# Will this change to a Trainium2 kernel pass its check?

The kernel runs 3 model parts in a row (gemma, jetmoe, whisper) on the 8 cores of one Trainium2 chip. It is written with Tile and Bass and kept as a source tree under src/, which a build step joins into one file. The check builds it, runs it in the instruction-level simulator with the race detector on, and compares the outputs with a reference. The source before the change passes.

## The change

~~~diff
--- a/src/schedule.py
+++ b/src/schedule.py
@@ -18,10 +18,12 @@
 from src.whisper.config import D as D_WHISPER
 from src.whisper.loads import load_first, load_third, second_loads
 from src.whisper.order import (
-    background, before_x, first_norm, first_residual, first_swap, mix, mlp_half as whisper_mlp, queries, scores, second_residual,
+    background, before_x, first_norm, first_residual, mix, mlp_half as whisper_mlp, queries, scores, second_residual,
     self_attention, spread_vectors,
 )
-from src.whisper.plan import open_exchange, place_first, place_late, place_middle, place_small, place_x
+from src.whisper.plan import (
+    open_exchange, open_first_exchange, place_first, place_late, place_middle, place_small, place_x,
+)
 def early_pieces(j, end, after=None):
     first = len(j.ring.slots)
     add_slots(j, end)
@@ -98,6 +100,7 @@
         hand_on(j, i)
     last_products(j, second_loads(w))
     place_small(w)
+    open_first_exchange(w)
     first_norm(w, banks)
     last_rows(j)
     load_third(w)
@@ -106,7 +109,6 @@
     collect_first(j)
     background(w)
 def whisper(j, w):
-    first_swap(w)
     self_attention(w, lambda: last_sums(j))
     end(j)
     place_late(w)
--- a/src/whisper/order.py
+++ b/src/whisper/order.py
@@ -38,13 +38,12 @@
     project_qkv(k, 1)
     out()
     evacuate_qk(k)
+    swap_c(k)
     project_qkv(k, 2)
     evacuate_v(k)
-def first_swap(k):
-    swap_c(k)
-    k.bg.run("T00 T01")
 def self_attention(k, meanwhile):
     run = k.bg.run
+    run("T00 T01")
     self_transposes(k)
     self_scores(k, 0)
     self_scores(k, 1)
@@ -56,29 +55,31 @@
     k.warm(1, 0)
     self_mix_o(k)
     gather_mix_o(k)
+    run("T20")
     self_transposes_c(k)
     self_scores(k, 2)
-    meanwhile()
+    run("T21")
     self_softmax(k, 2)
-    run("k_bias K00 K01 T20")
+    run("T30")
     self_mix_transpose(k, (2,))
     k.warm(1, 4)
     self_mix_c(k)
     gather_mix_c(k)
+    meanwhile()
     row_tables(k)
     clear_middle_head(k)
-    run("K10 K11 T21")
+    run("k_bias K00 K01 K10 K11 T31")
     k.stream.behind(k.middle[0], k.last)
 def first_residual(k):
     run = k.bg.run
     run("M0 own K20")
     k.res1 = residual(k, "residual", k.xb, 4, 0, "res1")
-    o_projection(k, lambda: run("K21 T30"), lambda: run("T31"))
+    o_projection(k, lambda: run("K21"), lambda: run("K30"))
     k.stream.behind(k.middle[1], k.sums_sent)
 def queries(k):
     bg = k.bg
-    bg.run("norms K30")
-    bg.run("T40 K31")
+    bg.run("norms K31")
+    bg.run("T40")
     fold_cq(k)
     bg.loads += k.late
     bg.run("T41 M2")
--- a/src/whisper/plan.py
+++ b/src/whisper/plan.py
@@ -62,6 +62,9 @@
     k.sel = m.tile("small", "sel", [120, 2, P])
     k.tok = m.tile("small", "tok", [120, 2, T])
     k.tokC = m.tile("small", "tokC", [120, TC])
+    k.qkc_in = m.tile("small", "qkc_in", [T, 2, 32])
+def open_first_exchange(k):
+    k.ex_first = k.net.open([k.qkc_in], sends=1, lanes=1)
 def place_late(k):
     m = k.map
     k.PT = m.tile("late1", "PT", [P, 12, 240])
@@ -89,7 +92,6 @@
     k.kcr = m.tile("kv", "kcr", [P, HF])
     k.vr = m.tile("kv", "vr", [P, NF, 192])
     k.vo = m.tile("kv", "vo", [P, NF, P])
-    k.qkc_in = m.tile("land", "qkc_in", [T, 2, 32])
     k.cqc = m.tile("land", "cqc", [T, 64])
     k.MO = m.tile("land", "MO", [P, N_CORES, T])
     k.MC = m.tile("land", "MC", [P, 2, T])
@@ -99,6 +101,6 @@
     k.ST1, k.ST2 = (m.tile("land", n, [T, N_CORES, 2], F32) for n in ("ST1", "ST2"))
     k.Y3 = m.tile("land", "Y3", [P, NK * T])
     k.OUT = m.tile("land", "OUT", [T, N_CORES, CW])
-    k.landing = [k.qkc_in, k.cqc, k.MO, k.MC, k.X1, k.kx, k.kcr, k.vr, k.vo, k.CO, k.CM, k.X2, k.ST1, k.ST2, k.Y3]
-    k.ex = k.net.open([*k.landing, k.OUT], sends=19, lanes=1, ledger=True)
+    k.landing = [k.cqc, k.MO, k.MC, k.X1, k.kx, k.kcr, k.vr, k.vo, k.CO, k.CM, k.X2, k.ST1, k.ST2, k.Y3]
+    k.ex = k.net.open([*k.landing, k.OUT], sends=18, lanes=1, ledger=True)
 
--- a/src/whisper/self_attn.py
+++ b/src/whisper/self_attn.py
@@ -58,5 +58,5 @@
     def moves(par):
         at = (128, 0)[par]
         return [(1, [(k.qkc_in[:, n, :], k.qk[:, n, at : at + 32])]) for n in range(2)]
-    k.ex.swap(moves).wait()
+    k.ex_first.swap(moves).wait()
 
~~~

## Review

The diff moves qkc_in from the land region to the small region and gives its swap an exchange of its own, ex_first. Where in src/ are qkc_in, the open calls, the small and land regions and the swap named?

~~~text
$ grep -rnE 'qkc_in|\.open\(|open_exchange|\"small\"|\"land\"|def swap|\.swap\(|place_small|\.landing' src
src/jetmoe/order.py:14:from src.jetmoe.plan import open_exchange, place_early, place_experts, place_routed, place_send, place_start
src/jetmoe/order.py:87:    open_exchange(k, *hand_over)
src/jetmoe/plan.py:66:def open_exchange(k, *hand_over):
src/jetmoe/plan.py:68:    k.ex = k.net.open(landing, sends=3 + 2 * len(BATCHES) + len(hand_over) * 2, lanes=7)
src/whisper/cross_attn.py:107:def swap_cq(k):
src/whisper/cross_kv.py:77:def swap_k(k, lo, hi):
src/whisper/cross_kv.py:84:    k.ex.swap(moves).wait()
src/whisper/cross_kv.py:85:def swap_v(k, lo, hi):
src/whisper/cross_kv.py:92:    k.ex.swap(moves).wait()
src/whisper/order.py:142:    look_back(k.nc, [*k.landing, k.hid, k.y3])
src/whisper/plan.py:52:def place_small(k):
src/whisper/plan.py:54:    k.hT = m.tile("small", "hT", [P, NK, T])
src/whisper/plan.py:55:    k.sP = m.tile("small", "sP", [T, 3, T])
src/whisper/plan.py:56:    k.qkT = m.tile("small", "qkT", [P, 2, T])
src/whisper/plan.py:57:    k.qkcT = m.tile("small", "qkcT", [64, 2, T])
src/whisper/plan.py:58:    k.sPT = [m.tile("small", f"sPT{n}", [T, 2 - n, T]) for n in range(2)]
src/whisper/plan.py:59:    k.mixO = m.tile("small", "mixO", [P, T])
src/whisper/plan.py:60:    k.mixC = m.tile("small", "mixC", [32, T])
src/whisper/plan.py:61:    k.s_mx, k.s_nm, k.s_sum, k.s_rl = (m.tile("small", "s_" + n, [T, 3], F32) for n in ("mx", "nm", "sum", "rl"))
src/whisper/plan.py:62:    k.sel = m.tile("small", "sel", [120, 2, P])
src/whisper/plan.py:63:    k.tok = m.tile("small", "tok", [120, 2, T])
src/whisper/plan.py:64:    k.tokC = m.tile("small", "tokC", [120, TC])
src/whisper/plan.py:86:def open_exchange(k):
src/whisper/plan.py:92:    k.qkc_in = m.tile("land", "qkc_in", [T, 2, 32])
src/whisper/plan.py:93:    k.cqc = m.tile("land", "cqc", [T, 64])
src/whisper/plan.py:94:    k.MO = m.tile("land", "MO", [P, N_CORES, T])
src/whisper/plan.py:95:    k.MC = m.tile("land", "MC", [P, 2, T])
src/whisper/plan.py:96:    k.X1, k.X2 = (m.tile("land", n, [P, NK, T]) for n in ("X1", "X2"))
src/whisper/plan.py:97:    k.CO = m.tile("land", "CO", [P, N_CORES, T])
src/whisper/plan.py:98:    k.CM = m.tile("land", "CM", [64, N_CORES, TC])
src/whisper/plan.py:99:    k.ST1, k.ST2 = (m.tile("land", n, [T, N_CORES, 2], F32) for n in ("ST1", "ST2"))
src/whisper/plan.py:100:    k.Y3 = m.tile("land", "Y3", [P, NK * T])
src/whisper/plan.py:101:    k.OUT = m.tile("land", "OUT", [T, N_CORES, CW])
src/whisper/plan.py:102:    k.landing = [k.qkc_in, k.cqc, k.MO, k.MC, k.X1, k.kx, k.kcr, k.vr, k.vo, k.CO, k.CM, k.X2, k.ST1, k.ST2, k.Y3]
src/whisper/plan.py:103:    k.ex = k.net.open([*k.landing, k.OUT], sends=19, lanes=1, ledger=True)
src/whisper/self_attn.py:22:        moves = [(ptc[0:32, n, :], k.qk[:, n, bass.ds(k.c_at, 32)]), (ptc[32:64, n, :], k.qkc_in[:, n, :])]
src/whisper/self_attn.py:57:def swap_c(k):
src/whisper/self_attn.py:60:        return [(1, [(k.qkc_in[:, n, :], k.qk[:, n, at : at + 32])]) for n in range(2)]
src/whisper/self_attn.py:61:    k.ex.swap(moves).wait()
src/schedule.py:24:from src.whisper.plan import open_exchange, place_first, place_late, place_middle, place_small, place_x
(51 lines in all)
~~~

The grep put qkc_in at src/whisper/plan.py line 92, the one exchange open at line 103 and place_small at lines 52 to 64, with uses in self_attn.py lines 22 and 60. What does plan.py give to small and its neighbours?

~~~text
$ cat -n src/whisper/plan.py | sed -n '1,80p'
1	from src.common.arena import Space
2	from src.common.types import F32, N_CORES, P
3	from src.whisper.config import CW, D, HF, NF, NK, NM, T, TC, UP
4	def place_x(k):
5	    k.x_landing = k.map.tile("x", "x", [P, D])
6	    k.x = k.x_landing[0:T, :]
7	def place_first(k):
8	    m: Space = k.map
9	    k.w_qkv = [m.tile("load1", "w_" + n, [P, NK, CW]) for n in "qkv"]
10	    k.w_ck = [m.tile("load1", f"w_ck{n}", [P, 5, 320]) for n in range(2)]
11	    k.b_qkv = m.tile("load1", "b_qkv", [1, 3, CW])
12	    k.b_ck = m.tile("load1", "b_ck", [1, 320])
13	    k.rowsO = m.tile("load1", "rowsO", [3, CW])
14	    k.b_cq = m.tile("load1", "b_cq", [1, CW])
15	    k.mem = [m.tile("load2", f"mem{f}", [P, D]) for f in range(4)]
16	    k.b_cv = m.tile("load2", "b_cv", [1, 320])
17	    k.w_oO = m.tile("load3", "w_oO", [P, N_CORES, CW])
18	    k.w_oC = m.tile("load3", "w_oC", [P, 2, CW])
19	    k.rowsA = m.tile("load3", "rowsA", [2, D])
20	    k.rowsB = m.tile("load3", "rowsB", [4, D])
21	    k.b_qkvb = m.tile("keep", "b_qkvb", [T, 3, CW])
22	    k.lnA = m.tile("keep", "lnA", [P, NK, 2], F32)
23	    k.lnB = m.tile("keep", "lnB", [P, NK, 4])
24	    k.mask = m.tile("keep", "mask", [T, T])
25	    k.second = m.tile("keep", "second", [1, 2])
26	    k.eps = m.tile("keep", "eps", [P, 1], F32)
27	    k.QA, k.QB, k.QC = (m.tile("keep", n, [P, 120]) for n in ("QA", "QB", "QC"))
28	    k.every16 = m.tile("keep", "every16", [P, 16])
29	    k.b_ckf = m.tile("keep", "b_ckf", [P, 3], F32)
30	    k.b_cvb = m.tile("keep", "b_cvb", [P, 320])
31	    k.own = m.tile("keep", "own", [80, 2, 7], F32)
32	    k.xb = m.tile("keep", "xb", [80, 2, T], F32)
33	    k.upGB = m.tile("keep", "upGB", [P, NM, 2], F32)
34	    k.xn = m.tile("temp", "xn", [T, D])
35	    k.qk = m.tile("temp", "qk", [T, 2, CW])
36	    k.v = m.tile("temp", "v", [T, CW])
37	def place_middle(k):
38	    m = k.map
39	    k.mem += [m.tile("w_mid", f"mem{f}", [P, D]) for f in (4, 5)]
40	    k.w_cq = m.tile("w_mid", "w_cq", [P, NK, CW])
41	    k.w_cv = [m.tile("w_mid", f"w_cv{n}", [P, 5, 320]) for n in range(2)]
42	    k.w_coO = m.tile("w_mid", "w_coO", [P, N_CORES, CW])
43	    k.w_up = m.tile("w_up", "w_up", [P, NK, UP])
44	    k.w_coC = m.tile("w_up", "w_coC", [64, 4, CW])
45	    k.b_up = m.tile("w_up", "b_up", [1, UP])
46	    k.w_down = m.tile("w_down", "w_down", [P, NM, D])
47	    k.P = [m.tile(region, f"P{j}", [120, 2 * HF]) for j, region in enumerate(("w_up", "w_down"))]
48	    k.memT = m.tile("memT", "memT", [P, NK, HF])
49	    k.kn = m.tile("kv", "kn", [P, 2 * HF])
50	    k.vn = m.tile("kv", "vn", [P, NF, 320])
51	    k.kco = m.tile("kv", "kco", [P, HF])
52	def place_small(k):
53	    m = k.map
54	    k.hT = m.tile("small", "hT", [P, NK, T])
55	    k.sP = m.tile("small", "sP", [T, 3, T])
56	    k.qkT = m.tile("small", "qkT", [P, 2, T])
57	    k.qkcT = m.tile("small", "qkcT", [64, 2, T])
58	    k.sPT = [m.tile("small", f"sPT{n}", [T, 2 - n, T]) for n in range(2)]
59	    k.mixO = m.tile("small", "mixO", [P, T])
60	    k.mixC = m.tile("small", "mixC", [32, T])
61	    k.s_mx, k.s_nm, k.s_sum, k.s_rl = (m.tile("small", "s_" + n, [T, 3], F32) for n in ("mx", "nm", "sum", "rl"))
62	    k.sel = m.tile("small", "sel", [120, 2, P])
63	    k.tok = m.tile("small", "tok", [120, 2, T])
64	    k.tokC = m.tile("small", "tokC", [120, TC])
65	def place_late(k):
66	    m = k.map
67	    k.PT = m.tile("late1", "PT", [P, 12, 240])
68	    k.cq_rows = m.tile("late1", "cq_rows", [2, 2, CW])
69	    k.row_of = m.tile("late1", "row_of", [2, 2, T])
70	    k.cq_gb = m.tile("late1", "cq_gb", [T, 2, CW], F32)
71	    k.cq = m.tile("late1", "cq", [T, CW])
72	    k.c_mx, k.c_nm, k.c_rl = (m.tile("late1", n, [120, 2], F32) for n in ("c_mx", "c_nm", "c_rl"))
73	    k.c_sum = m.tile("late1", "c_sum", [120, 3], F32)
74	    k.c_R = m.tile("late1", "c_R", [120, 2, T])
75	    k.c_RC = m.tile("late1", "c_RC", [120, TC])
76	    k.norm = m.tile("late1", "norm", [P, T + TC], F32)
77	    k.cmixO = m.tile("late1", "cmixO", [P, T])
78	    k.cmixC = m.tile("late1", "cmixC", [64, TC])
79	    k.res3 = m.tile("late1", "res3", [T, CW], F32)
80	    k.spread3 = m.tile("late2", "spread3", [P, 2, T], F32)
~~~

The grep shows schedule.py line 24 importing from src/whisper/plan.py, and the diff inserts open_first_exchange after place_small there. In which order does schedule.py run place_small, first_norm, open_exchange and the jetmoe calls around them?

~~~text
$ cat -n src/schedule.py | sed -n '26,105p'
26	    first = len(j.ring.slots)
27	    add_slots(j, end)
28	    load_ring(j, first, end, window=2, after=after)
29	def gemma(g, j):
30	    attention_half(g)
31	    place_gates(j)
32	    load_gates(j)
33	    first_units(g)
34	    other_units(g, 1)
35	    other_units(g, 2)
36	def gemma_to_jetmoe(g, j):
37	    place_output(g)
38	    j.x = in_place(g.out_all, D_JETMOE)
39	    j.pieces = weight_pieces(j.ins)
40	    place_ring(j)
41	    down_tile(g, 0)
42	    early_pieces(j, 3, g.half_product)
43	    first_part(j)
44	    early_pieces(j, EARLY)
45	    down_tile(g, 1)
46	    second_part(j)
47	    down_tile(g, 2)
48	    third_part(j)
49	    down_tile(g, 3, lambda: fourth_part(j))
50	    begin_start(j)
51	    turn_half(j, 0, 0, lambda: last_share(g))
52	    gather(j, 0)
53	    output_columns(g, 2)
54	    turn_half(j, 0, 1)
55	    gather(j, 1)
56	    turn_half(j, 1, 0)
57	    output_columns(g, 3)
58	    load_slots_in_use(j)
59	    load_flag(j)
60	    place_last_bank(j)
61	    turn_half(j, 1, 1)
62	    shared_tile(j, 0)
63	    gather(j, 2)
64	    turn_half(j, 2, 0)
65	    shared_tile(j, 1)
66	    turn_half(j, 2, 1)
67	    end_gemma(g)
68	def jetmoe(g, j, w):
69	    store_gemma(g, range(NT - 1))
70	    look_back(g.nc, [g.out_all[NT - 1]])
71	    add_slots(j, RING)
72	    load_ring(j, EARLY, RING)
73	    store_gemma(g, [NT - 1])
74	    last_tiles(j)
75	    g.map.free("rows")
76	    j.map.free("hidden")
77	    fall_back(j)
78	    j.map.free("keep", "temp")
79	    place_x(w)
80	    gate_projection(j, w.x_landing)
81	    load_ring(j, RING, None)
82	    up_projection(j)
83	def jetmoe_to_whisper(j, w):
84	    def hand_on(k, i):
85	        cols = batch_columns(i)
86	        n = min(cols.stop, D_WHISPER) - cols.start
87	        if n > 0:
88	            to_everyone(k.ex, w.x_landing, slice(cols.start, cols.start + n), k.near[i][0:OWN:TB, 0, 0:n])
89	    rows(j)
90	    place_first(w)
91	    load_first(w)
92	    w.warm = Warm(w, j.warm.zeros)
93	    before_x(w)
94	    banks = [j.bank[b] for b in j.map.banks("turned")[1]]
95	    spread_vectors(w, banks)
96	    for i in range(LAST):
97	        sum_batch(j, i)
98	        hand_on(j, i)
99	    last_products(j, second_loads(w))
100	    place_small(w)
101	    first_norm(w, banks)
102	    last_rows(j)
103	    load_third(w)
104	    place_middle(w)
105	    open_exchange(w)
~~~

plan.py lines 52 to 64 place fifteen tiles in small, and schedule.py lines 100 to 105 run place_small and first_norm before open_exchange. Hazards: a peer's write before qkc_in is free, small overlapping jetmoe memory, swap count mismatch, background order. What do first_norm, self_attention, first_residual and the start of queries run, and in which order do they name the pieces T20 to K30?

~~~text
$ cat -n src/whisper/order.py | sed -n '1,80p'
1	from src.common.order import Background, look_back
2	from src.common.spread import feature_columns
3	from src.whisper.columns import co_projection, o_projection, residual
4	from src.whisper.config import CW, NK, T
5	from src.whisper.cross_attn import (
6	    cross_mix, cross_norm, cross_out, cross_q, cross_q_tiles, cross_qc_tile, cross_scores, cross_softmax,
7	    cross_spread, cross_transpose, fold_cq, spread_cq, swap_cq,
8	)
9	from src.whisper.cross_kv import kv_units, reads, swap_k, swap_v
10	from src.whisper.layer_norm import ln1_normalize, ln1_transpose
11	from src.whisper.loads import late_loads, middle_loads
12	from src.whisper.mlp import (
13	    down, exchange_partials, final_residual, fold_up, fold_up_columns, gather_output, mlp, reduce_columns, store,
14	)
15	from src.whisper.prologue import clear_middle_head, constants, core_registers, qkv_bias, residual_columns, row_tables
16	from src.whisper.self_attn import (
17	    evacuate_qk, evacuate_v, gather_mix_c, gather_mix_o, project_qkv, self_mix_c, self_mix_o, self_mix_transpose,
18	    self_scores, self_softmax, self_transposes, self_transposes_c, swap_c,
19	)
20	def before_x(k):
21	    k.nc.scalar.preload_act_table_set("natural_log_exp_and_others")
22	    constants(k)
23	    core_registers(k)
24	def spread_vectors(k, banks):
25	    a, b = (bank[:] for bank in banks)
26	    feature_columns(k, k.rowsA, k.lnA, a[:, 0 : 2 * NK].rearrange("p (a n) -> p a n", n=2))()
27	    qkv_bias(k, b[0:T, 0 : 3 * CW].rearrange("t (n c) -> t n c", n=3))
28	def background(k):
29	    k.bg = Background(k, kv_units(k), reads)
30	    k.late = late_loads(k)
31	    k.middle = middle_loads(k)
32	def first_norm(k, banks):
33	    k.warm(6, 0)
34	    ln1_normalize(k)
35	    ln1_transpose(k, banks)
36	    out = residual_columns(k)
37	    project_qkv(k, 0)
38	    project_qkv(k, 1)
39	    out()
40	    evacuate_qk(k)
41	    project_qkv(k, 2)
42	    evacuate_v(k)
43	def first_swap(k):
44	    swap_c(k)
45	    k.bg.run("T00 T01")
46	def self_attention(k, meanwhile):
47	    run = k.bg.run
48	    self_transposes(k)
49	    self_scores(k, 0)
50	    self_scores(k, 1)
51	    run("T10 T11")
52	    k.warm(2, 0)
53	    self_softmax(k, 0)
54	    self_softmax(k, 1)
55	    self_mix_transpose(k, (0, 1))
56	    k.warm(1, 0)
57	    self_mix_o(k)
58	    gather_mix_o(k)
59	    self_transposes_c(k)
60	    self_scores(k, 2)
61	    meanwhile()
62	    self_softmax(k, 2)
63	    run("k_bias K00 K01 T20")
64	    self_mix_transpose(k, (2,))
65	    k.warm(1, 4)
66	    self_mix_c(k)
67	    gather_mix_c(k)
68	    row_tables(k)
69	    clear_middle_head(k)
70	    run("K10 K11 T21")
71	    k.stream.behind(k.middle[0], k.last)
72	def first_residual(k):
73	    run = k.bg.run
74	    run("M0 own K20")
75	    k.res1 = residual(k, "residual", k.xb, 4, 0, "res1")
76	    o_projection(k, lambda: run("K21 T30"), lambda: run("T31"))
77	    k.stream.behind(k.middle[1], k.sums_sent)
78	def queries(k):
79	    bg = k.bg
80	    bg.run("norms K30")
~~~

order.py lines 28 to 31 build Background from kv_units and reads, and lines 46 to 77 give the old order T20 after K01 and T30 after K21; the change puts T20, T21, T30 and K30 earlier, and K31 before T40. What does src/whisper/cross_kv.py, imported at line 9, make of these unit names: tiles and banks?

~~~text
$ cat -n src/whisper/cross_kv.py | sed -n '1,78p'
1	from itertools import count
2	from src.common.matmul import accumulate, affine, copy, turn
3	from src.common.types import ACT, ALU, BF16, DVE, P, ts
4	from src.whisper.config import HF, NF, NK
5	from src.whisper.prologue import vector_units
6	def transpose(k, f, half):
7	    def unit():
8	        pt = k.map.bank("memT", [P, 5, P], BF16, turn=half)
9	        k.last = turn(k.nc, k.const.ident, [(pt[:, a, :], k.mem[f][:, 5 * half + a :: NK]) for a in range(5)])
10	        dst = k.memT[:, 5 * half : 5 * half + 5, ts(f, P)]
11	        return lambda: copy(k.nc, (DVE, ACT)[half], dst, pt[:])
12	    return unit
13	def k_heads(k, f, n, bank):
14	    cell = {}
15	    dst, bias = k.kn[:, HF * n + 128 * f : HF * n + 128 * f + 128], k.b_ckf[:, n : n + 1]
16	    cols = slice(192 * n, 192 * n + 128)
17	    def multiply(half):
18	        pairs = [(k.w_ck[half][:, a, cols], k.memT[:, 5 * half + a, ts(f, P)]) for a in range(5)]
19	        k.last = accumulate(k.nc, cell["ps"][:], pairs, first=half == 0, last=half == 1)
20	    def first():
21	        cell["ps"] = bank([P, P])
22	        multiply(0)
23	    def second():
24	        multiply(1)
25	        ps = cell["ps"]
26	        if n == 0:
27	            return lambda: k.nc.vector.tensor_scalar(out=dst, in0=ps[:], scalar1=bias, scalar2=None, op0=ALU.add)
28	        return lambda: affine(k.nc, ACT, dst, ps[:], 1.0, bias)
29	    def whole():
30	        first()
31	        return second()
32	    return first, second, whole
33	def k_middle(k, f, bank):
34	    def unit():
35	        ps = bank([P, P])
36	        for a in range(NK):
37	            for b in range(2):
38	                k.nc.tensor.matmul(
39	                    ps[64 * b : 64 * b + 64, :], lhsT=k.w_ck[a // 5][:, a % 5, 128:192],
40	                    rhs=k.memT[:, a, ts(f + b, P)], start=a == 0, stop=a == NK - 1,
41	                )
42	        def out():
43	            for b in range(2):
44	                half = slice(64 * b, 64 * b + 64)
45	                affine(k.nc, ACT, k.kco[0:64, ts(f + b, P)], ps[half, :], 1.0, k.b_ckf[half, 2:3])
46	        return out
47	    return unit
48	def v_frames(k, f, bank):
49	    cell = {}
50	    def pairs(half):
51	        return [(k.memT[:, 5 * half + a, ts(f, P)], k.w_cv[half][:, a, :]) for a in range(5)]
52	    def first():
53	        cell["ps"] = bank([P, 320])
54	        k.last = accumulate(k.nc, cell["ps"][:], pairs(0), last=False)
55	    def second():
56	        ps = cell["ps"]
57	        k.last = accumulate(k.nc, ps[:], pairs(1), first=False)
58	        return lambda: k.nc.vector.tensor_tensor(out=k.vn[:, f, :], in0=ps[:], in1=k.b_cvb[:], op=ALU.add)
59	    return first, second
60	def reads(name, pending):
61	    return pending[0] == "T" and name[0] != "T" and pending[1] == name[1]
62	def kv_units(k):
63	    k.kv_banks, turns = "kv", count()
64	    def bank(shape):
65	        return k.map.bank(k.kv_banks, shape, turn=next(turns))
66	    units = vector_units(k, bank)
67	    for f in range(NF):
68	        v = v_frames(k, f, bank)
69	        for n in range(2):
70	            units[f"T{f}{n}"] = transpose(k, f, n)
71	            for part, unit in zip(("a", "b", ""), k_heads(k, f, n, bank)):
72	                units[f"K{f}{n}{part}"] = unit
73	            units[f"V{f}{n}"] = v[n]
74	        if f % 2 == 0:
75	            units[f"M{f}"] = k_middle(k, f, bank)
76	    return units
77	def swap_k(k, lo, hi):
78	    at = slice(128 * lo, 128 * hi)
~~~

cross_kv.py shows that a T unit writes a memT bank by half and defers its copy, that M units read frames f and f+1, while reads at lines 60 and 61 matches one frame digit. When are deferred copies emitted, and what does look_back do, in src/common/order.py, imported by src/whisper/order.py line 1?

~~~text
$ cat -n src/common/order.py | sed -n '1,70p'
1	from concourse import mybir
2	from src.common.types import P
3	def run(steps, count=None):
4	    while count is None or count > 0:
5	        try:
6	            next(steps)
7	        except StopIteration:
8	            return
9	        if count is not None:
10	            count -= 1
11	def start_after(tc, what, earlier, reason="keep bulk loads out of the exchange's way"):
12	    data = mybir.DependencyInfo(mybir.DependencyClass.Sync, mybir.DependencyReason.DATA)
13	    tc.add_manual_dep(what, earlier.ins.name, data, reason=reason)
14	def ignore(tc, later, earlier, reason):
15	    for one in earlier:
16	        tc.declare_no_dep(later.ins, one.ins, reason=reason)
17	def look_back(nc, tiles):
18	    nc.sync.keepalive_nop([nc.sync.lower_ap(tile[:]) for tile in tiles])
19	WIDTH = 512
20	def make_zeros(k, region):
21	    zeros = k.map.tile(region, "zeros", [P, WIDTH])
22	    k.nc.vector.memset(zeros[:], 0.0)
23	    return zeros
24	class Warm:
25	    def __init__(self, k, zeros, place=None):
26	        self.k, self.zeros = k, zeros
27	        self.place = place or (lambda bank: k.map.bank(bank, [P, WIDTH]))
28	    def __call__(self, count, bank):
29	        out, zeros = self.place(bank), self.zeros
30	        for _ in range(count):
31	            self.k.nc.tensor.matmul(out[:], zeros[:, 0:P], zeros[:], start=True, stop=True)
32	class Background:
33	    def __init__(self, k, units, needs):
34	        self.k, self.units, self.needs = k, units, needs
35	        self.evacuate, self.pending = None, ""
36	        self.loads = []
37	    def run(self, names, load=True):
38	        for name in names.split():
39	            assert not self.pending or not self.needs(name, self.pending), (name, self.pending)
40	            after = self.units.pop(name)()
41	            self.settle()
42	            self.evacuate, self.pending = after, name
43	            if self.loads and load:
44	                self.k.stream.behind([self.loads.pop(0)], self.k.last)
45	    def settle(self):
46	        if self.evacuate:
47	            self.evacuate()
48	        self.evacuate, self.pending = None, ""
~~~

Background.run emits a copy at the next unit, lines 40 to 42, so T20, T21 and T30 now stay pending over self-attention steps; the assertion at line 39 holds for the new order read so far. Where in src/common are the memT banks that cross_kv.py line 8 takes, the small region, net.open and swap?

~~~text
$ grep -rnE 'memT"|memT=|memT:|small\b|def open|def swap|def bank|sums_sent|\.bank\("|kv_banks|def moves|ledger' src/common
src/common/arena.py:33:    def bank(self, layer, bank, shape, dtype, name):
src/common/arena.py:47:    def banks(self, what):
src/common/arena.py:49:    def bank(self, what, shape, dtype=F32, turn=0):
src/common/plan.py:71:    "memT": _on("slot9", 0, 16384),
src/common/plan.py:74:    "small": _on("slot2", 0, 8192),
src/common/plan.py:131:        "memT": (0, 1),
src/common/exchange.py:26:    def open(self, outs, sends, lanes, ledger=False):
src/common/exchange.py:27:        block = Block(self, f"stream{self.opened % self.STREAMS}", outs, sends, lanes, ledger, first=not self.opened)
src/common/exchange.py:33:    def __init__(self, net, stream, outs, sends, lanes, ledger, first):
src/common/exchange.py:34:        self.net, self.nc, self.ledger = net, net.nc, ledger
src/common/exchange.py:52:        if self.ledger:
src/common/exchange.py:69:    def swap(self, moves):
src/common/exchange.py:111:        if self.ledger:
~~~

The grep points to src/common/plan.py lines 71, 74 and 131: small is 8192 bytes of slot2 and memT is given (0, 1). Which banks do the self-attention steps share with memT?

~~~text
$ cat -n src/common/plan.py | sed -n '62,141p'
62	    "x": (_end(_JETMOE, "temp"), 2560),
63	    "load1": _on("sg", 0, 18432),
64	    "load2": _on("hs_all", 0, 11264),
65	    "load3": _on("shared", 8192, 8704),
66	    "keep": _on("keep", 0, 4288),
67	    "temp": _on("temp", 0, 3584),
68	    "w_mid": _on("slot5", 0, 18432),
69	    "w_up": _on("slot7", 0, 18432),
70	    "w_down": _on("slot3", 0, 18432),
71	    "memT": _on("slot9", 0, 16384),
72	    "kv": _on("routed", 0, 16384),
73	    "land": _on("slot0", 0, 16384),
74	    "small": _on("slot2", 0, 8192),
75	    "residual": _on("early", 0, 5504),
76	    "late1": _on("rows", 0, 12288),
77	    "residual2": _on("rows", 12288, 3968),
78	    "late2": _on("arrive", 0, 8192),
79	}
80	PLAN = {"all": _ALL, "gemma": _GEMMA, "jetmoe": _JETMOE, "whisper": _WHISPER}
81	BANKS = {
82	    "gemma": {
83	        "xT": (0, 1, 6),
84	        "k": 2,
85	        "v": 3,
86	        "q": (4, 5),
87	        "rot": 7,
88	        "scores": 6,
89	        "pT": 1,
90	        "mix": 7,
91	        "g_a2": 0,
92	        "g_m2": 2,
93	        "y": (2, 3),
94	        "row_y": 1,
95	        "row_x": 7,
96	        "row_z": 0,
97	        "sum_y": 0,
98	        "sum_x": 6,
99	        "sum_z": 0,
100	        "x1T": 0,
101	        "r2": 6,
102	        "w_gate": (4, 2),
103	        "w_up": (5, 3),
104	        "w_gate_section": (0, 2, 4),
105	        "w_up_section": (1, 3, 5),
106	        "y2": (6, 7),
107	    },
108	    "jetmoe": {
109	        "route": 5,
110	        "weigh": 4,
111	        "all": tuple(range(N_BANKS)),
112	        "x_turned": (6, 0),
113	        "shared": (0, 0, 6, 0),
114	        "shared_turned": (6, 7),
115	        "shared_rows": (6, 7),
116	        "gathered": (1, 2, 3, 4, 5, 7),
117	        "dense": (1, 2, 3, 6),
118	        "cut": ({"vector": 0, "scalar": 1}, {"vector": 2, "scalar": 3}, {"vector": 4}, {"scalar": 5}),
119	        "turned": ((6, 7), (6, 7), (6, 7), (6, 7)),
120	        "sums": ({"vector": 0, "scalar": 1}, {"vector": 2, "scalar": 3}, {"vector": 2}, {"scalar": 3}),
121	    },
122	    "whisper": {
123	        "x_own": 1,
124	        "qk": 0,
125	        "v": 1,
126	        "qkT": 5,
127	        "qkcT": 7,
128	        "self_scores": (6, 5, 7),
129	        "self_pT": 6,
130	        "self_mix": 5,
131	        "memT": (0, 1),
132	        "kv": (2, 3, 4),
133	        "kv_last": (6, 7),
134	        "columns": (5, 6),
135	        "gram": 7,
136	        "cq_rows": 0,
137	        "cq_gb": 5,
138	        "cq": 7,
139	        "cqT": 7,
140	        "cqcT": 5,
141	        "cross_scores": (0, 3),
~~~

BANKS lines 131 and 132 give memT banks 0 and 1 and kv banks 2 to 4, while self_scores, self_pT, self_mix, qkT and qkcT use 5 to 7, so the pending T copies meet none of these. The grep showed src/common/exchange.py line 27 choosing a stream by opened modulo STREAMS. What does the extra open do to streams and semaphores?

~~~text
$ cat -n src/common/exchange.py | sed -n '1,80p'
1	import concourse.bass as bass
2	from concourse.kernels.custom_comms import collective
3	from src.common.topology import Topology
4	from src.common.types import ALL, ALU, POOL, as_ap
5	RING = 42
6	EVERY_PAIR = 16
7	def _dims(n):
8	    return " ".join("abcd"[:n])
9	def slots(n):
10	    return dict(repeat=f"R p {_dims(n)} -> S p R {_dims(n)}")
11	def stacked(n):
12	    return dict(repeat=f"R p {_dims(n)} -> S (R p) {_dims(n)}")
13	def dealt(n):
14	    return dict(rearrange=f"R (S p) {_dims(n)} -> S (R p) {_dims(n)}")
15	class Arrival:
16	    def __init__(self, block, slot, count, landing):
17	        self.block, self.slot, self.count, self.landing = block, slot, count, landing
18	    def wait(self):
19	        self.block.cc.wait_inc(self.slot, self.count, acquire=self.landing)
20	class Exchange:
21	    STREAMS = 4
22	    def __init__(self, tc):
23	        self.tc, self.nc = tc, tc.nc
24	        self.topology = Topology(tc)
25	        self.opened = 0
26	    def open(self, outs, sends, lanes, ledger=False):
27	        block = Block(self, f"stream{self.opened % self.STREAMS}", outs, sends, lanes, ledger, first=not self.opened)
28	        self.opened += 1
29	        return block
30	    def sum_to_owners(self, parts, mine):
31	        collective(self.tc, "ReduceScatter", ALU.add, ALL, ins=[parts], outs=[mine])
32	class Block:
33	    def __init__(self, net, stream, outs, sends, lanes, ledger, first):
34	        self.net, self.nc, self.ledger = net, net.nc, ledger
35	        n = RING if first else sends + lanes
36	        self.block = net.tc.collective(
37	            replica_groups=ALL, shared_outs=[as_ap(o) for o in outs], sems=n, stream=stream
38	        )
39	        self.cc = self.block.__enter__()
40	        slots = list(self.cc.sems)[n - sends - lanes :]
41	        self.arrivals, self.lanes = slots[:sends], slots[sends:]
42	        self.unread = []
43	        self.unread_by_root = []
44	    @property
45	    def last_send(self):
46	        return self.cc.last_trigger
47	    def _sent(self):
48	        if self.block is not None:
49	            self.block.__exit__(None, None, None)
50	            self.block = None
51	    def _lane(self):
52	        if self.ledger:
53	            return self.lanes[0]
54	        lane = self.lanes.pop(0)
55	        self.lanes.append(lane)
56	        while any(u[0] is lane for u in self.unread):
57	            self._settle_oldest()
58	        return lane
59	    def everyone(self, dst, src, tracked=False, **pattern):
60	        slot, how = self.arrivals.pop(0), {}
61	        if not tracked:
62	            lane = how["local_sem"] = self._lane()
63	            self.unread.append((lane, self.nc.gpsimd.remote_dma_broadcast_local_sem_inc, [src]))
64	        count = self.cc.remote_dma_broadcast_einops(dst, src, remote_sem=slot, **how, **pattern)
65	        self._sent()
66	        return Arrival(self, slot, count, [dst])
67	    def both(self, piece):
68	        return self.swap(lambda parity: [(flip, [piece(parity)]) for flip in (1, 0)])
69	    def swap(self, moves):
70	        slot, lane, topology = self.arrivals.pop(0), self._lane(), self.net.topology
71	        for arm, rank in topology.arms(POOL):
72	            chosen, transfers = moves(rank % 2), []
73	            for n, (flip, pieces) in enumerate(chosen):
74	                peer = topology.peer(arm, rank ^ flip).pa
75	                to = [([src], [bass.Dst(dst, rid=peer.rid, pnc=peer.pnc, write_sem=slot.sem)]) for dst, src in pieces]
76	                mask = topology.share(arm, rank ^ flip, n, len(chosen))
77	                copy = dict(pieces=to, alu_op=bass.HOSTGEN_ALU_COPY)
78	                transfers.append(bass.RemoteDMATransfer(dma_engine_mask=mask, **copy))
79	            self.cc.remote_dma_fused(transfers, local_sem=lane)
80	        every = [piece for parity in range(2) for _, pieces in moves(parity) for piece in pieces]
~~~

exchange.py answers in part: four streams, semaphores sends plus lanes per block after the first, which takes RING, 42; their reuse stays open. BANKS line 136 puts cq_rows in bank 0, where half 0 of memT lies; the change leaves T40 pending at fold_cq, since K31 now precedes it. Does fold_cq, imported from src/whisper/cross_attn.py, take that bank first?

~~~text
$ cat -n src/whisper/cross_attn.py | sed -n '1,50p'
1	import concourse.bass as bass
2	from src.common.exchange import slots
3	from src.common.matmul import accumulate, copy, product, scaled_sum, turn
4	from src.common.norms import exponentials, negative_max
5	from src.common.spread import split
6	from src.common.types import ACT, ALU, BF16, DVE, F32, P
7	from src.whisper.config import CW, HF, NA, NB, NK, SCALE, T, TC
8	from src.whisper.layer_norm import token_stats
9	def fold_cq(k):
10	    nc = k.nc
11	    rows = k.map.bank("cq_rows", [2, CW])
12	    pairs = [(k.lnB[:, a, 0:2], k.w_cq[:, a, :]) for a in range(NK)]
13	    k.last = accumulate(nc, rows[:], pairs + [(k.second[:], k.b_cq[:])])
14	    full = k.map.tile("late1", "cq_full", [2, CW], F32)
15	    copy(nc, DVE, full[:], rows[:])
16	    split(nc, k.cq_rows[:, 0, :], k.cq_rows[:, 1, :], full[:])
17	    for n in range(2):
18	        copy(nc, DVE, k.row_of[:, n, :], k.const.ident[0:2, n : n + 1].broadcast_to([2, T]))
19	def spread_cq(k):
20	    ps = k.map.bank("cq_gb", [T, 2, CW])
21	    for n in range(2):
22	        accumulate(k.nc, ps[:, n, :], [(k.row_of[:, n, :], k.cq_rows[:, part, :]) for part in range(2)])
23	    copy(k.nc, ACT, k.cq_gb[:], ps[:])
24	def cross_q(k):
25	    nc = k.nc
26	    ps = k.map.bank("cq", [T, CW])
27	    accumulate(nc, ps[:], [(k.X1[:, a, :], k.w_cq[:, a, :]) for a in range(NK)])
28	    nmean, rstd = token_stats(k, k.ST1, "ln2")
29	    tmp = k.map.tile("late1", "cq_tmp", [T, CW], F32)
30	    scaled_sum(nc, tmp[:], k.cq_gb[:, 0, :], nmean, ps[:])
31	    scaled_sum(nc, k.cq[:], tmp[:], rstd, k.cq_gb[:, 1, :])
32	def cross_q_tiles(k):
33	    pt = k.map.bank("cqT", [P, T], BF16)
34	    turn(k.nc, k.const.ident, [(pt[:], k.cq[:, bass.ds(k.o_at, 128)])])
35	    for tile, n, cols in ((k.QA, NA, slice(0, NA)), (k.QB, NB, slice(NA, T))):
36	        for h in range(2):
37	            p = slice(64 * h, 64 * h + 64)
38	            copy(k.nc, DVE, tile[p, n * h : n * h + n], pt[p, cols])
39	def cross_qc_tile(k):
40	    ptc = k.map.bank("cqcT", [64, TC])
41	    product(k.nc, ptc[:], k.cqc[:], k.const.ident[:T, bass.ds(k.t_at, TC)])
42	    copy(k.nc, DVE, k.QC[0:64, 2 * NB : 120], ptc[:])
43	def cross_scores(k, j):
44	    s = k.map.bank("cross_scores", [120, 3, 512], turn=j)
45	    flat = s[:].rearrange("p b n -> p (b n)")
46	    q = (k.QA, k.QB)[j]
47	    for lo, hi in ((0, 512), (512, 768), (768, 1024), (1024, 1280), (1280, 1536)):
48	        at = lo % HF
49	        if lo < HF:
50	            parts = [(q[:], k.kn[:, bass.ds(k.k_at + at, hi - lo)]), (k.QC[:], k.kco[:, at : at + hi - lo])]
~~~

Yes: fold_cq takes cq_rows, bank 0, at cross_attn.py line 11, and multiplies into it at line 13, while the deferred T40 copy of cross_kv.py line 11 is emitted by the T41 step. Does bank in src/common/arena.py, lines 33 and 49, release the earlier tile at once, wait for it or refuse the late read?

~~~text
$ cat -n src/common/arena.py | sed -n '1,62p'
1	from src.common.plan import BANKS, BANK_BYTES, N_BANKS, PLAN, SBUF_BYTES
2	from src.common.types import BF16, F32, I32
3	_BYTES = {BF16: 2, F32: 4, I32: 4}
4	_ALIGN = 32
5	def bytes_of(shape, dtype):
6	    size = _BYTES[dtype]
7	    for n in shape[1:]:
8	        size *= n
9	    return -(-size // _ALIGN) * _ALIGN
10	class Arena:
11	    def __init__(self, sbuf, psum):
12	        self.sbuf, self.psum = sbuf, psum
13	        self.claims = {}
14	        self.names = set()
15	        self.bank_tiles = 0
16	    def claim(self, layer, region):
17	        key = layer, region
18	        if key not in self.claims:
19	            start, size = PLAN[layer][region]
20	            assert start % _ALIGN == 0 and start + size <= SBUF_BYTES, key
21	            for other, (lo, hi, _) in self.claims.items():
22	                assert start + size <= lo or hi <= start, f"{key} lies on {other}, which is not free"
23	            self.claims[key] = [start, start + size, 0]
24	        return self.claims[key]
25	    def tile(self, layer, region, name, shape, dtype):
26	        claim, size = self.claim(layer, region), bytes_of(shape, dtype)
27	        start, end, used = claim
28	        assert start + used + size <= end, f"{layer} {region}: no room for {name}, {used} + {size} of {end - start}"
29	        assert (layer, name) not in self.names, f"two tiles of {layer} are named {name}"
30	        self.names.add((layer, name))
31	        claim[2] += size
32	        return self.sbuf.tile(list(shape), dtype, name=f"{layer}_{name}", offset=start + used)
33	    def bank(self, layer, bank, shape, dtype, name):
34	        assert 0 <= bank and bank + -(-bytes_of(shape, dtype) // BANK_BYTES) <= N_BANKS
35	        self.bank_tiles += 1
36	        return self.psum.tile(list(shape), dtype, name=f"{layer}_{name}_{self.bank_tiles}", offset=bank * BANK_BYTES)
37	class Space:
38	    def __init__(self, arena, layer):
39	        self.arena, self.layer = arena, layer
40	    def tile(self, region, name, shape, dtype=BF16):
41	        return self.arena.tile(self.layer, region, name, shape, dtype)
42	    def tiles(self, region, specs):
43	        return {name: self.tile(region, name, *spec) for name, *spec in specs}
44	    def free(self, *regions):
45	        for region in regions:
46	            del self.arena.claims[self.layer, region]
47	    def banks(self, what):
48	        return BANKS[self.layer][what]
49	    def bank(self, what, shape, dtype=F32, turn=0):
50	        bank = BANKS[self.layer].get(what, what)
51	        bank = bank[turn % len(bank)] if isinstance(bank, tuple) else bank
52	        return self.arena.bank(self.layer, bank, shape, dtype, what)
~~~

arena.py lines 33 to 36 check the bank's range and pass its byte offset to psum.tile, so the library decides what a late read of an overlaid tile becomes. In lib/concourse, what do the lines on overlapping tiles, stale tiles, release and deadlock say of an old tile read after a new one was allocated there?

~~~text
$ grep -rnE 'stale|[Dd]eadlock|released? (tile|before|after|when)|use.after|overlapping tile|overlaps? (with )?(a |another |live )|reads? .*(after|released)' lib/concourse/tile.py
(library or docs, not printed)
~~~

The grep in lib/concourse/tile.py named a slot deadlock near line 93 and did not settle how a late read of an overlaid tile is treated. The conflict of the T40 copy and cq_rows in bank 0 remains decisive; in Tile it is likely a cycle. Does the check stop on that conflict?

## Verdict

1. The change gives qkc_in an exchange of its own and moves T20, T21, T30 and K30 earlier; queries now runs "norms K31", then "T40", then fold_cq.
2. Background.run (src/common/order.py lines 40 to 42) emits a unit's copy after the next unit. Before, K31 followed T40 and so emitted its copy before fold_cq. Now T40 is still pending there.
3. T40 holds memT turn 0, bank 0 (src/common/plan.py line 131; cross_kv.py lines 8 to 11). fold_cq takes cq_rows, also bank 0 (plan.py line 136; cross_attn.py lines 11 to 15), writes it on the tensor engine and copies it on DVE. The T40 copy, also on DVE for half 0, is emitted later, in the T41 step.
4. If the new tile waits for every access to the old one, the fold_cq matmul waits for the T40 copy, which stands behind fold_cq's copy on DVE, which waits for that matmul. This is likely a cycle of tile slots. A bad read is the alternative; the library lines read do not decide it.
5. The pending T20, T21 and T30 copies lie in banks 0 and 1; the self-attention tiles made while they are pending lie in 5 to 7, warm(1, 4) in bank 4. The assertion at line 39 holds for the order read.
6. Open: semaphore reuse behind the extra open, the handshake for slot2, and the later last_sums.

Forecast: deadlock.

## The check

~~~text
tile_stack_gemma_jetmoe_whisper_b.py: 50 modules, 3282 lines
E   concourse.bass_interp.DeadlockException: Deadlock detected!
E   Tile whisper_cq_rows_157_8759 (needed by I-8760, InstMatmult from src/common/matmul.py:4) is waiting for a slot of tag 'offset=0 bytes=2048 bufs=1 align_bytes=32' of pool 'psum' (bufs=1); all of that tag's slots are held by whisper_memT_156_8752.
E   If the tiles on a line above must be live at the same time, raise bufs= for their tag or give some of them another tag.
E   If tiles on the same bytes must be live at the same time, give one of them other bytes, for example with offset= or a larger ring window.
Core 0 deadlocked waiting for tile slot whisper_cq_rows_157_8759 (space=PSUM, bytes=262144, tag=Some("offset=0 bytes=2048 bufs=1 align_bytes=32_psum_98")) in I-8760
(cores stuck: [0]; every core's waits and its program are in check.log)
1 failed
~~~

## Finding the cause

The output answers yes: cq_rows waits for bank 0, held by a memT tile. The remedy is to let a K unit run between T40 and fold_cq. What follows in queries and in the later steps of the changed src/whisper/order.py that depends on the place of T40 and K31?

~~~text
$ cat -n src/whisper/order.py | sed -n '40,118p'
40	    evacuate_qk(k)
41	    swap_c(k)
42	    project_qkv(k, 2)
43	    evacuate_v(k)
44	def self_attention(k, meanwhile):
45	    run = k.bg.run
46	    run("T00 T01")
47	    self_transposes(k)
48	    self_scores(k, 0)
49	    self_scores(k, 1)
50	    run("T10 T11")
51	    k.warm(2, 0)
52	    self_softmax(k, 0)
53	    self_softmax(k, 1)
54	    self_mix_transpose(k, (0, 1))
55	    k.warm(1, 0)
56	    self_mix_o(k)
57	    gather_mix_o(k)
58	    run("T20")
59	    self_transposes_c(k)
60	    self_scores(k, 2)
61	    run("T21")
62	    self_softmax(k, 2)
63	    run("T30")
64	    self_mix_transpose(k, (2,))
65	    k.warm(1, 4)
66	    self_mix_c(k)
67	    gather_mix_c(k)
68	    meanwhile()
69	    row_tables(k)
70	    clear_middle_head(k)
71	    run("k_bias K00 K01 K10 K11 T31")
72	    k.stream.behind(k.middle[0], k.last)
73	def first_residual(k):
74	    run = k.bg.run
75	    run("M0 own K20")
76	    k.res1 = residual(k, "residual", k.xb, 4, 0, "res1")
77	    o_projection(k, lambda: run("K21"), lambda: run("K30"))
78	    k.stream.behind(k.middle[1], k.sums_sent)
79	def queries(k):
80	    bg = k.bg
81	    bg.run("norms K31")
82	    bg.run("T40")
83	    fold_cq(k)
84	    bg.loads += k.late
85	    bg.run("T41 M2")
86	    spread_cq(k)
87	    bg.run("K40")
88	    swap_k(k, 0, 4)
89	    bg.run("T50 T51 K41")
90	    cross_q(k)
91	    bg.run("K50 K51 M4 v_bias", load=False)
92	    swap_cq(k)
93	    cross_q_tiles(k)
94	    bg.settle()
95	    swap_k(k, 4, 6)
96	    k.kv_banks = "kv_last"
97	    k.res2 = residual(k, "residual2", k.x1f, 5, 2, "res2", more=6)
98	def value(k, f, load=True):
99	    k.bg.run("V%d0 V%d1" % (f, f), load=load)
100	    k.bg.settle()
101	    swap_v(k, f, f + 1)
102	def scores(k):
103	    k.bg.run("V00 V01 V10 V11")
104	    k.bg.settle()
105	    swap_v(k, 0, 2)
106	    cross_scores(k, 0)
107	    cross_qc_tile(k)
108	    cross_softmax(k, 0)
109	    value(k, 2)
110	    cross_scores(k, 1)
111	    cross_softmax(k, 1)
112	    k.nc.scalar.preload_act_table_set("gelu_apprx_tanh_and_others")
113	    value(k, 3)
114	    value(k, 4, load=False)
115	    cross_norm(k, 0)
116	    value(k, 5, load=False)
117	def mix(k):
118	    for j, g in ((0, 0), (1, 0), (0, 1), (1, 1)):
~~~

Lines 81 to 85 show that nothing runs between T40 and fold_cq, and that T41 is the next unit. K31 reads frame 3, and T31's copy is emitted at M0 on line 75, so K31 can follow T40. Does the check pass with K31 back between T40 and fold_cq?

The message says that cq_rows, a tile at offset 0 of PSUM, waits for the slot held by the memT tile of T40. BANKS puts cq_rows in bank 0 and memT in banks 0 and 1, T40 taking turn 0. Background.run (src/common/order.py lines 40 to 42) emits a unit's copy after the next unit. The change to queries in src/whisper/order.py, lines 81 and 82, runs K31 before T40, so T40 is pending when fold_cq takes bank 0 and multiplies into it. The copy that would free the bank is emitted only in the T41 step, line 85, after fold_cq. Before the change, K31 followed T40 and emitted that copy first.

~~~diff
--- a/src/whisper/order.py
+++ b/src/whisper/order.py
@@ -78,8 +78,8 @@
     k.stream.behind(k.middle[1], k.sums_sent)
 def queries(k):
     bg = k.bg
-    bg.run("norms K31")
-    bg.run("T40")
+    bg.run("norms")
+    bg.run("T40 K31")
     fold_cq(k)
     bg.loads += k.late
     bg.run("T41 M2")
~~~

The build should get past cq_rows, because K31 emits the T40 copy before fold_cq, and K31's own pending product lies in a kv bank, 2 to 4. The check likely passes; the reuse of semaphores behind the extra exchange and the handshake for slot2 were not read to the end.

~~~text
tile_stack_gemma_jetmoe_whisper_b.py: 50 modules, 3282 lines
E   concourse.bass_interp.WorkerRaceCondition: Worker process crashed during simulation: 2 (exit code 1), 3 (exit code 1), 4 (exit code 1), 6 (exit code 1), 7 (exit code 1), 8 (exit code 1)
E   Worker 2 raised bass_rust.SemaphoreRace: Pool (I-22701) clears semaphore 137:collective_11_88 from 32 to 0 but is not ordered after these increments of it, which may then land after it:
E     Pool (I-7690) (incremented it to 32)
E   (The other workers' errors are in this exception's `raised`, and on stderr.)
1 failed
~~~

No: the build now passes, and the run reports a semaphore race on collective_11, whose clear I-22701 is not ordered after the increment by I-7690. Which instructions are I-7690 and I-22701, and what does check.log print about collective_11 in the other workers?

~~~text
$ grep -rnE 'I-7690\b|I-22701\b|SemaphoreRace|collective_11_|src/whisper/(self_attn|plan)|exchange.py:' check.log
29:bass_rust.SemaphoreRace: Pool (I-22701) clears semaphore 137:collective_11_88 from 32 to 0 but is not ordered after these increments of it, which may then land after it:
44:bass_rust.SemaphoreRace: Pool (I-22701) clears semaphore 137:collective_11_88 from 32 to 0 but is not ordered after these increments of it, which may then land after it:
59:bass_rust.SemaphoreRace: Pool (I-22701) clears semaphore 137:collective_11_88 from 32 to 0 but is not ordered after these increments of it, which may then land after it:
74:bass_rust.SemaphoreRace: Pool (I-22701) clears semaphore 137:collective_11_88 from 32 to 0 but is not ordered after these increments of it, which may then land after it:
89:bass_rust.SemaphoreRace: Pool (I-22701) clears semaphore 137:collective_11_88 from 32 to 0 but is not ordered after these increments of it, which may then land after it:
104:bass_rust.SemaphoreRace: Pool (I-22701) clears semaphore 137:collective_11_88 from 32 to 0 but is not ordered after these increments of it, which may then land after it:
120:E   Worker 2 raised bass_rust.SemaphoreRace: Pool (I-22701) clears semaphore 137:collective_11_88 from 32 to 0 but is not ordered after these increments of it, which may then land after it:
121:E     Pool (I-7690) (incremented it to 32)
~~~

The grep shows one clear, I-22701, in six reports of the race, with an increment by Pool I-7690. It did not show the source lines of either instruction. What do the lines of check.log around the first reports print of the increments, the traceback and the source?

~~~text
$ cat -n check.log | sed -n '14,76p'
14	INFO: coresim phase fork 8 workers: 0.15s wall, 0.14s cpu in this process
15	INFO: coresim phase copy 0.2 GB of inputs into 8 cores (0.3 GB used in place): 0.03s wall, 0.10s cpu in this process
16	Worker 6 failed:
29	bass_rust.SemaphoreRace: Pool (I-22701) clears semaphore 137:collective_11_88 from 32 to 0 but is not ordered after these increments of it, which may then land after it:
31	Worker 8 failed:
44	bass_rust.SemaphoreRace: Pool (I-22701) clears semaphore 137:collective_11_88 from 32 to 0 but is not ordered after these increments of it, which may then land after it:
46	Worker 2 failed:
59	bass_rust.SemaphoreRace: Pool (I-22701) clears semaphore 137:collective_11_88 from 32 to 0 but is not ordered after these increments of it, which may then land after it:
61	Worker 3 failed:
74	bass_rust.SemaphoreRace: Pool (I-22701) clears semaphore 137:collective_11_88 from 32 to 0 but is not ordered after these increments of it, which may then land after it:
76	Worker 4 failed:
~~~

The printed lines of check.log do not show the increments' source lines; one per arm is likely, as in swap at lines 71 to 79. What do the remaining lines of src/common/exchange.py do with lane, ledger and unread after a send?

~~~text
$ cat -n src/common/exchange.py | sed -n '68,140p'
68	        return self.swap(lambda parity: [(flip, [piece(parity)]) for flip in (1, 0)])
69	    def swap(self, moves):
70	        slot, lane, topology = self.arrivals.pop(0), self._lane(), self.net.topology
71	        for arm, rank in topology.arms(POOL):
72	            chosen, transfers = moves(rank % 2), []
73	            for n, (flip, pieces) in enumerate(chosen):
74	                peer = topology.peer(arm, rank ^ flip).pa
75	                to = [([src], [bass.Dst(dst, rid=peer.rid, pnc=peer.pnc, write_sem=slot.sem)]) for dst, src in pieces]
76	                mask = topology.share(arm, rank ^ flip, n, len(chosen))
77	                copy = dict(pieces=to, alu_op=bass.HOSTGEN_ALU_COPY)
78	                transfers.append(bass.RemoteDMATransfer(dma_engine_mask=mask, **copy))
79	            self.cc.remote_dma_fused(transfers, local_sem=lane)
80	        every = [piece for parity in range(2) for _, pieces in moves(parity) for piece in pieces]
81	        self._sent()
82	        self.unread.append((lane, EVERY_PAIR, [src for _, src in every]))
83	        return Arrival(self, slot, EVERY_PAIR, [dst for dst, _ in every])
84	    def root(self, place, src, landing, tracked=False):
85	        slot, lane, topology = self.arrivals.pop(0), None if tracked else self._lane(), self.net.topology
86	        self.unread_by_root += [] if tracked else [(lane, src)]
87	        for arm, rank in topology.arms(POOL):
88	            if not rank:
89	                self.cc.wait_inc(slot, topology.root_increments, acquire=landing)
90	                continue
91	            root, mask = topology.peer(arm, 0).pa, topology.engines(arm, 0)
92	            how = {} if tracked else {"local_sem": lane}
93	            self.cc.remote_dma(
94	                place(rank), src, remote_sem=slot, pid=root.pnc, routing_id=root.rid, dma_engine_mask=mask, **how
95	            )
96	        self._sent()
97	    def settle_root(self):
98	        for arm, rank in self.net.topology.arms(POOL):
99	            if rank:
100	                count = self.net.topology.engines(arm, 0).bit_count()
101	                for sent_on, source in self.unread_by_root:
102	                    self.cc.wait_inc(sent_on, count, acquire_for_writing=[source])
103	    def _settle_oldest(self):
104	        lane, count, sources = self.unread.pop(0)
105	        self.cc.wait_inc(lane, count, acquire_for_writing=sources, block_collective=True)
106	    def release(self, tile):
107	        name = tile[:].tensor.name
108	        while any(src.tensor.name == name for u in self.unread for src in u[2]):
109	            self._settle_oldest()
110	    def settle(self):
111	        if self.ledger:
112	            total, sources = sum(u[1] for u in self.unread), [src for u in self.unread for src in u[2]]
113	            self.unread = [(self.lanes[0], total, sources)]
114	        while self.unread:
115	            self._settle_oldest()
~~~

Lines 51 to 58, 81 to 83 and 103 to 115 show that a swap's send leaves its lane unwaited until settle, release or, on reuse of the lane in a block without ledger, _lane waits for it; that is a likely account of an increment unordered with the clear. Where in src/ are settle, release and settle_root called on an exchange, and is ex_first among them?

~~~text
$ grep -rnE '\.settle\(|\.settle_root\(|\.release\(|net\.open\(|ex_first|k\.ex = |\.unread|last_send' src
src/jetmoe/order.py:117:    k.ex.settle()
src/jetmoe/order.py:118:    k.ex.settle_root()
src/jetmoe/plan.py:68:    k.ex = k.net.open(landing, sends=3 + 2 * len(BATCHES) + len(hand_over) * 2, lanes=7)
src/whisper/order.py:94:    bg.settle()
src/whisper/order.py:100:    k.bg.settle()
src/whisper/order.py:104:    k.bg.settle()
src/whisper/order.py:138:    k.ex.settle()
src/whisper/plan.py:67:    k.ex_first = k.net.open([k.qkc_in], sends=1, lanes=1)
src/whisper/plan.py:105:    k.ex = k.net.open([*k.landing, k.OUT], sends=18, lanes=1, ledger=True)
src/whisper/columns.py:40:    k.sums_sent = k.ex.last_send
src/whisper/self_attn.py:61:    k.ex_first.swap(moves).wait()
src/gemma/order_mlp.py:35:    k.ex.settle()
src/gemma/order_mlp.py:36:    k.ex_hid = k.net.open(k.hid.values(), sends=12, lanes=5)
src/gemma/order_mlp.py:57:            k.ex_hid.release(k.hid_mine[n % len(k.hid_mine)])
src/gemma/order_mlp.py:76:        k.ex_hid.settle()
src/gemma/order_mlp.py:77:        k.ex.settle()
src/gemma/order_mlp.py:85:    k.ex_out.settle()
src/gemma/plan.py:65:    k.ex = k.net.open(landing, sends=24, lanes=6)
src/gemma/plan.py:77:    k.ex_out = k.net.open([k.rows["z"], *k.out_all], sends=8, lanes=8)
src/common/order.py:41:            self.settle()
src/common/exchange.py:42:        self.unread = []
src/common/exchange.py:43:        self.unread_by_root = []
src/common/exchange.py:45:    def last_send(self):
src/common/exchange.py:56:        while any(u[0] is lane for u in self.unread):
src/common/exchange.py:63:            self.unread.append((lane, self.nc.gpsimd.remote_dma_broadcast_local_sem_inc, [src]))
src/common/exchange.py:82:        self.unread.append((lane, EVERY_PAIR, [src for _, src in every]))
src/common/exchange.py:86:        self.unread_by_root += [] if tracked else [(lane, src)]
src/common/exchange.py:101:                for sent_on, source in self.unread_by_root:
src/common/exchange.py:104:        lane, count, sources = self.unread.pop(0)
src/common/exchange.py:108:        while any(src.tensor.name == name for u in self.unread for src in u[2]):
src/common/exchange.py:112:            total, sources = sum(u[1] for u in self.unread), [src for u in self.unread for src in u[2]]
src/common/exchange.py:113:            self.unread = [(self.lanes[0], total, sources)]
src/common/exchange.py:114:        while self.unread:
~~~

The list shows settle for jetmoe's and gemma's exchanges and, at src/whisper/order.py line 138, for k.ex; ex_first appears at plan.py line 67 and self_attn.py line 61 with no settle. What precedes and follows line 138 where a settle of ex_first could stand?

~~~text
$ cat -n src/whisper/order.py | sed -n '117,146p'
117	def mix(k):
118	    for j, g in ((0, 0), (1, 0), (0, 1), (1, 1)):
119	        cross_transpose(k, j, g)
120	    k.warm(1, 6)
121	    cross_mix(k, [(g, f) for g in range(2) for f in range(4)] + [(0, 4), (1, 4)], first=True)
122	    cross_norm(k, 1)
123	    cross_spread(k)
124	    k.warm(1, 6)
125	    cross_mix(k, [(0, 5), (1, 5)], last=True)
126	    cross_out(k)
127	def second_residual(k):
128	    fold_up(k)
129	    co_projection(k, lambda: k.warm(2, 3))
130	    fold_up_columns(k)
131	    k.stream.behind(k.bg.loads, k.sums_sent)
132	    final_residual(k)
133	    k.warm(7, 6)
134	def mlp_half(k):
135	    mlp(k)
136	    down(k)
137	    exchange_partials(k)
138	    k.ex.settle()
139	    k.warm(6, 5)
140	    reduce_columns(k)
141	    gather_output(k)
142	    look_back(k.nc, [k.x_landing, *k.w_qkv, *k.w_ck, *k.mem[:4], k.w_oO, k.w_oC, k.rowsB, k.rowsO, k.b_up])
143	    look_back(k.nc, [*k.landing, k.hid, k.y3])
144	    store(k)
~~~

The race reports say that the count had reached 32, while exchange.py line 82 books EVERY_PAIR, 16, for one swap. What do the lines of lib/concourse/tile.py on remote_dma_fused, local_sem and the clearing of a block's semaphores say of the amount by which a lane rises?

~~~text
$ grep -rnE 'def remote_dma_fused|local_sem|clears? (the|its|every|all)|def wait_inc|increments? (of|by)' lib/concourse/tile.py
(library or docs, not printed)
~~~

whisper/order.py lines 137 to 140 show settle of k.ex right after exchange_partials, a place for ex_first too. The grep in lib/concourse/tile.py pointed to wait_inc at line 727 and, near 778, to a REBASE and a held local_sem wait. What do those lines require of a wait on a lane, and does the count of 16 fit?

~~~text
$ cat -n lib/concourse/tile.py | sed -n '727,800p'
(library or docs, not printed)
~~~

By the docstring of wait_inc, tile.py lines 746 and 747, block_collective=True makes the call a wait for the semaphore that Pool carries out. It did not settle why the count reads 32; an earlier use of the semaphore is likely. Does a settle of ex_first beside line 138 order the clear?

The message says that Pool I-22701 clears semaphore 137, collective_11, without order after an increment that took it to 32. It is likely the lane of ex_first. swap in src/common/exchange.py names the lane as local_sem at line 79, and books its 16 increments in unread at line 82; the wait on it is issued in _settle_oldest, lines 103 to 105, reached from _lane, release or settle. Arrival.wait at line 19 concerns the other slot, the arrivals. The change moved swap_c from k.ex to ex_first (self_attn.py line 61). k.ex is settled at src/whisper/order.py line 138, and the grep over src/ shows no settle or release of ex_first, so the lane's increments have no wait before the clear.

~~~diff
--- a/src/whisper/order.py
+++ b/src/whisper/order.py
@@ -135,6 +135,7 @@
     mlp(k)
     down(k)
     exchange_partials(k)
+    k.ex_first.settle()
     k.ex.settle()
     k.warm(6, 5)
     reduce_columns(k)
~~~

Pool waits for the send of swap_c to finish before k.ex is settled, so the clear of semaphore 137 should be ordered after its increment and the race report should go. The check likely passes; the count of 32 is not accounted for from the lines read and remains the doubt.

~~~text
tile_stack_gemma_jetmoe_whisper_b.py: 50 modules, 3283 lines
Relative error of output 0 in the simulator: 7.878e-03
Relative error of output 1 in the simulator: 8.922e-03
Relative error of output 2 in the simulator: 1.004e-02
1 passed
~~~

The fix was run again with one part left out at a time (lines of the changed kernel):
- src/whisper/order.py:81: needed; without it: E   concourse.bass_interp.DeadlockException: Deadlock detected!
- src/whisper/order.py:138: needed; without it: E   concourse.bass_interp.WorkerRaceCondition: Worker process crashed during simulation: 2 (exit code 1), 3 (exit code 1), 4 (exit code 1), 5 (exit code 1), 6 (exit code 1)

## Why

Two faults lay in the change. In src/whisper/order.py, queries ran K31 before T40, so T40's deferred copy was still pending when fold_cq took cq_rows in bank 0, where T40's memT tile lay. The build stopped with cq_rows waiting for that slot; with K31 moved between T40 and fold_cq it got through. The run then reported a SemaphoreRace on collective_11. Adding ex_first.settle() let the check pass; leaving it out brought back a WorkerRaceCondition. No printed line names semaphore 137 as ex_first's lane; that is likely.

The first try mended only the deadlock: swap_c had left k.ex, which is settled, for ex_first, which had no settle.

In these runs the check passed where a unit emitted T40's copy before fold_cq and swap_c's exchange was settled, and failed where either was missing.

Read before the verdict: src/whisper/plan.py:1-80, src/schedule.py:26-105, src/whisper/order.py:1-80, src/whisper/cross_kv.py:1-78, src/common/order.py:1-70, src/common/plan.py:62-141, src/common/exchange.py:1-80, src/whisper/cross_attn.py:1-50, src/common/arena.py:1-62.
